# Will this change to a Trainium2 kernel pass its check?

The kernel runs 3 model parts in a row (beit, dsv2, gptneo) on the 8 cores of one Trainium2 chip. It is written with Tile and Bass and kept as a source tree under src/, which a build step joins into one file. The check builds it, runs it in the instruction-level simulator with the race detector on, and compares the outputs with a reference. The source before the change passes.

## The change

~~~diff
--- a/src/beit/stages.py
+++ b/src/beit/stages.py
@@ -45,10 +45,9 @@
     nc, tc, arena, c, s, t = k.nc, k.tc, k.arena, k.c, k.s, k.b
     done = {}
     with tc.tile_critical(name="beit_in", done=done):
-        nc.sync.wait_ge(s.pe, 1)
         sp = k.load(done, "dsv2.wqr", "dsv2.wqr")
         sp = stream.own(nc, s, done, dsv2_loads.own_tiles(k.d, k.ins, k.on_sp), k.d.wkvo, sp)
-        k.load(done, "beit.wo", "dsv2.grow", sp)
+        k.load(done, "beit.wo", "dsv2.lift", sp)
         warm(nc, arena, c, 5, 12)
         at = norm_in.run(nc, arena, c, t, s)
         done.update({(s.dve, at[2] - 1): [c.cols_a[:]], (s.dve, at[2]): [c.cols_b[:]]})
@@ -68,7 +67,7 @@
         with tc.tile_critical(name="beit_out", done=done):
             stream.behind(nc, t.mixr[:])
             k.load(done, "beit.wup", "beit.wdn")
-            warm(nc, arena, c, 6, 11)
+            warm(nc, arena, c, 6, 13)
             at = out_proj.project(nc, arena, c, t, s)
             warm(nc, arena, c, 6, 12)
             at = out_proj.norm(nc, arena, c, t, s, at)
--- a/src/common/order.py
+++ b/src/common/order.py
@@ -1,9 +1,9 @@
 ORDER = (
     "beit.x0", "beit.x1", "beit.x2", "beit.x3", "beit.wq", "beit.wk", "beit.wv", "beit.hank0", "beit.hank1",
-    "dsv2.wqr", "beit.wo", "beit.bor", "beit.lsr", "dsv2.cos", "dsv2.sin", "dsv2.grow",
+    "dsv2.wqr", "beit.wo", "beit.bor", "beit.lsr", "dsv2.cos", "dsv2.sin", "dsv2.grow", "dsv2.lift",
     "beit.wup", "beit.wdn",
     "dsv2.wg0",
-    "dsv2.lift", "gptneo.k0", "gptneo.k1", "dsv2.wo", "dsv2.wu0",
+    "gptneo.k0", "gptneo.k1", "dsv2.wo", "dsv2.wu0",
     "dsv2.wu4", "dsv2.wg2", "dsv2.wu2", "dsv2.wg1", "dsv2.wu1", "dsv2.sg1", "dsv2.su1", "dsv2.wd0", "dsv2.wd1", "dsv2.wd2", "dsv2.wd3",
     "gptneo.wk", "gptneo.wv",
     "gptneo.wq", "gptneo.v0", "gptneo.v1", "gptneo.wo",
--- a/src/dsv2/finish.py
+++ b/src/dsv2/finish.py
@@ -18,7 +18,7 @@
         nc.vector.wait_ge(*mark)
     return mark
 def add_up_on_pe(nc, arena, c, t, h, n, bank):
-    part, own, rows = {2: (t.yall2, t.y1n2, t.x2n[:, 2, 0:128]), 3: (t.yall3, t.y1n3, t.x2n[:, 2, 128:256])}[n]
+    part, own, rows = {1: (t.yall1, t.y1n1, t.x2n[:, 1, :]), 2: (t.yall2, t.y1n2, t.x2n[:, 2, 0:128]), 3: (t.yall3, t.y1n3, t.x2n[:, 2, 128:256])}[n]
     y = arena.bank(bank, part.shape[2])
     nc.vector.wait_ge(*h.mark("pe", accumulate(nc, y, ((c.eye[:], part[:, r, :]) for r in range(8)))))
     return h.mark("dve", nc.vector.tensor_tensor(own[:], y, rows, ALU.add))
--- a/src/dsv2/stages.py
+++ b/src/dsv2/stages.py
@@ -17,7 +17,7 @@
         done = {}
         with tc.tile_critical(name="dsv2_entry", done=done):
             nc.sync.wait_ge(s.pe, 3)
-            k.load(done, "dsv2.lift", "dsv2.wu0")
+            k.load(done, "gptneo.k0", "dsv2.wu0")
             warm(nc, arena, c, 1, 3)
             at = latents.norm(nc, arena, c, t, s)
             query.piece(nc, arena, t, 0)
@@ -43,20 +43,20 @@
                                  c.eye, c.ones, c.mask, *arena.banks])
         for n, (dst, src) in enumerate(zip((t.mix0, t.mix1, t.mix2, t.mix3), mix.sent(t))):
             gather(cc, n, dst[:], src[:])
-        gptneo.keys(k, 0)
+        for h in range(2):
+            gptneo.keys(k, h)
 def experts(k):
     nc, tc, arena, c, s, t = k.nc, k.tc, k.arena, k.c, k.s, k.d
     with tc.collective(replica_groups=EVERY, shared_outs=[x[:] for x in (*hidden.landed(t), t.ssall)], sems=5) as cc:
         done = {}
         with tc.tile_critical(name="dsv2_out", done=done):
-            warm(nc, arena, c, 3, 4)
+            warm(nc, arena, c, 3, 3)
             at = out_proj.run(nc, arena, c, t, s)
             done.update({(s.dve, 6): [t.xgs0[:]], (s.dve, 7): [t.xgs1[:]], (s.dve, 9): [t.xgs2[:]], (s.dve, 10): [t.xgs3[:]], (s.dve, 11): [t.x2T[:]]})
             settle(done, s, at, [t.wo, t.mix0, t.mix1, t.mix2, t.mix3, *landing(k), t.mine, t.resid, t.residg, c.cols_b, c.ones, c.eye,
                                  *[arena.banks[i] for i in (0, 1, 3, 4, 5)]])
         for n, (dst, src) in enumerate(zip(hidden.landed(t), out_proj.sent(t))):
             gather(cc, n, dst[:], src[:])
-        gptneo.keys(k, 1)
         done = {}
         with tc.tile_critical(name="dsv2_ss", done=done):
             at = out_proj.squares(nc, arena, c, t, s)
--- a/src/gptneo/stages.py
+++ b/src/gptneo/stages.py
@@ -31,20 +31,20 @@
         nc.vector.wait_ge(*of_q)
         nc.vector.wait_ge(*of_rst)
         of_qb = qkv.query(nc, arena, t, h)
-        summed1 = add_up(nc, d, h, d.yall1, 1)
         tile.fill(14)
         of_k, of_v = (qkv.project(nc, arena, t, h, s, name) for name in ("wk", "wv"))
         nc.vector.wait_ge(*of_k)
         of_prod = qkv.key(nc, arena, t, h)
         nc.vector.wait_ge(*of_v)
         of_vn = qkv.value(nc, arena, t, h)
+        summed1 = add_up_on_pe(nc, arena, c, d, h, 1, 0)
         k.tile = tile
-        for q in range(3):
+        for q in (1, 2):
             finish(done, tile.free[q], arena.banks[q])
         finish(done, tile.free[1], tile.sent(0))
         finish(done, tile.free[2], tile.sent(1))
-        finish(done, summed, d.yall0, d.y1n0, t.xb)
-        finish(done, summed1, d.yall1, d.y1n1, d.four, d.x2n)
+        finish(done, summed, d.yall0, d.y1n0, d.four, t.xb)
+        finish(done, summed1, d.yall1, d.y1n1, d.x2n, arena.banks[0])
         finish(done, of_rst, arena.banks[6])
         finish(done, of_qb, t.qb, t.qf, arena.banks[4])
         finish(done, of_prod, t.kn, t.prod, arena.banks[5])
~~~

## Review

The diff moves the sum of yall1 to the tensor engine path in src/gptneo/stages.py and hands tiles and banks to different finish marks. Starting from that hunk: which waits, banks and marks stand around add_up_on_pe(…, 1, 0)?

~~~text
$ cat -n src/gptneo/stages.py | sed -n '1,75p'
1	from src.common.counts import Counts, finish
2	from src.common.exchange import gather
3	from src.common.sems import settle
4	from src.dsv2.down import Rows
5	from src.dsv2.finish import add_up, add_up_on_pe
6	from src.gptneo import attention as mix
7	from src.gptneo import norm, out_proj, qkv, weights
8	def keys(k, h):
9	    nc, arena, c, s, t = k.nc, k.arena, k.c, k.s, k.g
10	    done = {}
11	    with k.tc.tile_critical(name=f"gptneo_keys{h}", done=done):
12	        at = weights.turn_keys(nc, arena, c, t, s, h)
13	        settle(done, s, at, [t.kp, c.eye, *[arena.banks[i] for i in weights.BANKS]])
14	def begin(k):
15	    nc, arena, c, s, t, d, h, done = k.nc, k.arena, k.c, k.s, k.g, k.d, Counts(k.s), {}
16	    with k.tc.tile_critical(name="gptneo_qkv", done=done):
17	        nc.scalar.preload_act_table_set("natural_log_exp_and_others")
18	        tile = Rows(nc, arena, d, h, 2)
19	        norm.bias(nc, c, t, h)
20	        of_x = norm.sum_up(nc, arena, c, t, d, h)
21	        tile.fill(3)
22	        total = norm.over_features(nc, arena, c, h, 5, t.xT, of_x)
23	        of_hg, of_sq = norm.centre(nc, arena, c, t, h, total)
24	        tile.fill(4)
25	        nc.tensor.wait_ge(*of_hg)
26	        of_q = qkv.project(nc, arena, t, h, s, "wq")
27	        var = norm.over_features(nc, arena, c, h, 6, t.sq, of_sq)
28	        of_rst = norm.root(nc, arena, c, t, h, var)
29	        out_proj.base(nc, c, t, h)
30	        summed = add_up(nc, d, h, d.yall0, 0)
31	        nc.vector.wait_ge(*of_q)
32	        nc.vector.wait_ge(*of_rst)
33	        of_qb = qkv.query(nc, arena, t, h)
34	        summed1 = add_up(nc, d, h, d.yall1, 1)
35	        tile.fill(14)
36	        of_k, of_v = (qkv.project(nc, arena, t, h, s, name) for name in ("wk", "wv"))
37	        nc.vector.wait_ge(*of_k)
38	        of_prod = qkv.key(nc, arena, t, h)
39	        nc.vector.wait_ge(*of_v)
40	        of_vn = qkv.value(nc, arena, t, h)
41	        k.tile = tile
42	        for q in range(3):
43	            finish(done, tile.free[q], arena.banks[q])
44	        finish(done, tile.free[1], tile.sent(0))
45	        finish(done, tile.free[2], tile.sent(1))
46	        finish(done, summed, d.yall0, d.y1n0, t.xb)
47	        finish(done, summed1, d.yall1, d.y1n1, d.four, d.x2n)
48	        finish(done, of_rst, arena.banks[6])
49	        finish(done, of_qb, t.qb, t.qf, arena.banks[4])
50	        finish(done, of_prod, t.kn, t.prod, arena.banks[5])
51	        finish(done, of_vn, t.vn, t.rst, arena.banks[7])
52	        settle(done, s, h.last(), [d.y16all, d.hid, d.wd, t.xT, t.cen, t.hg, t.sq, t.wq, t.wk, t.wv,
53	                                   c.eye, c.ones, c.cols_a, c.cols_b, c.eps5])
54	def attend(k):
55	    nc, arena, c, s, t, d, h, done = k.nc, k.arena, k.c, k.s, k.g, k.d, Counts(k.s), {}
56	    with k.tc.tile_critical(name="gptneo_mix", done=done):
57	        tile, tile.h = k.tile, h
58	        of_sc = mix.scores(nc, arena, c, t, h, lambda: tile.fill(1))
59	        of_p, of_diag = mix.softmax(nc, arena, c, t, h, of_sc)
60	        tile.fill(6)
61	        of_mix = mix.mix(nc, arena, c, t, h, s, of_p, of_diag)
62	        of_os = out_proj.share(nc, arena, t, h, s, of_mix)
63	        finish(done, add_up_on_pe(nc, arena, c, d, h, 2, 1), d.yall2, d.y1n2, arena.banks[1])
64	        finish(done, tile.free[3], tile.sent(1), arena.banks[3])
65	        finish(done, of_os, t.os)
66	        settle(done, s, h.last(), [t.qb, t.prod, t.kp, t.sT, t.small, t.pe, t.p, t.diag, t.pT, t.vp, t.vn, t.mix, t.wo, d.x2n, d.hid, d.wd,
67	                                   c.eye, c.eye32, c.ones32, *[arena.banks[i] for i in (4, 5, 6, 7)]])
68	def sent(k, cc):
69	    t = k.g
70	    gather(cc, 9, t.oall[:], t.os[:].rearrange("p t j -> p (t j)"))
71	def seed(k):
72	    out_proj.seed(k.nc, k.arena, k.c, k.g)
73	    return [k.g.xb, k.c.eye32, k.arena.banks[6], k.arena.banks[7]]
74	def output(k):
75	    arena, s, t, h, done = k.arena, k.s, k.g, Counts(k.s), {}
~~~

The hunk sums yall1 into bank 0 after qkv.value, while Rows from src/dsv2/down.py uses banks 0 to 2 in gptneo_qkv and its free[0] is handed out at line 43. From the import at line 4: which row tiles use bank 0, when is it drained, and does tile.fill(14) leave Rows writing there?

~~~text
$ cat -n src/dsv2/down.py | sed -n '1,60p'
1	import concourse.bass as bass
2	from concourse import mybir
3	from src.common.order import NUMBER
4	from src.common.pe import accumulate
5	from src.common.sems import RING
6	from src.dsv2.config import HID_TILES
7	ALU = mybir.AluOpType
8	def last_tokens(nc, arena, t, s, pid):
9	    out = arena.bank(4, 256)
10	    for part in ("wd0", "wd1", "wd2", "wd3"):
11	        load = NUMBER["dsv2." + part]
12	        nc.tensor.wait_ge(s.ring[load % RING], 16 * (load // RING + 1))
13	    for j in range(16):
14	        mm = accumulate(nc, out[:, j * 16:(j + 1) * 16],
15	                        ((t.wd[0:n, kk, j * 128:(j + 1) * 128], t.hid[0:n, kk, 368:384]) for kk, n in enumerate(HID_TILES)))
16	    mm.then_inc(s.pe, 1)
17	    nc.vector.wait_ge(s.pe, 1)
18	    nc.vector.tensor_copy(t.y16s[:], out.rearrange("p (j t) -> p j t", j=16)).then_inc(s.dve, 1)
19	    own = t.y16s[:, bass.ds(pid * 2, 2), :]
20	    nc.gpsimd.wait_ge(s.dve, 1)
21	    nc.gpsimd.tensor_tensor(own, own, t.x2T[:, :, 368:384], ALU.add).then_inc(s.pool, 1)
22	    return 1, 0, 1, 1
23	class Rows:
24	    def __init__(self, nc, arena, t, h, a):
25	        self.nc, self.arena, self.t, self.h, self.a = nc, arena, t, h, a
26	        self.todo = [(q, kk) for q in range(4) for kk in range(7)]
27	        self.free = []
28	    def fill(self, n=28):
29	        nc, t, h = self.nc, self.t, self.h
30	        for q, kk in self.todo[:n]:
31	            k, bank = HID_TILES[kk], self.arena.bank(q)
32	            mm = nc.tensor.matmul(bank, t.hid[0:k, kk, self.a * 128:(self.a + 1) * 128], self.features(t.wd[0:k, kk, :], q),
33	                                  start=kk == 0, stop=kk == 6)
34	            if kk == 6:
35	                nc.scalar.wait_ge(*h.mark("pe", mm))
36	                dst = self.features(self.sent()[:], q) if self.a < 2 else self.sent(q // 2)[:, :, q % 2 * 64:q % 2 * 64 + 64]
37	                self.free.append(h.mark("act", nc.scalar.copy(dst, bank if self.a < 2 else bank.rearrange("p (s c) -> p s c", s=8))))
38	        del self.todo[:n]
39	    def features(self, x, q):
40	        return x[:, q * 512:(q + 1) * 512] if self.a < 2 else x.rearrange("p (s n c) -> p n s c", s=8, n=4)[:, q, :, :]
41	    def sent(self, half=0):
42	        t = self.t
43	        return (t.ysrc0, t.ysrc1, (t.ysrc2, t.ysrc3)[half])[self.a]
~~~

Bank 0 takes the first seven products of Rows, filled by the calls of 3 and 4, and the scalar engine copies it out at line 37; fill(14) then covers q 1 and 2, so Rows does not write bank 0 again there. Those lines put no tensor-engine wait on free[0]. Which finish.py waits stand before the new sum, and what do the two versions read?

~~~text
$ cat -n src/dsv2/finish.py | sed -n '1,45p'
1	from concourse import mybir
2	from src.common.pe import accumulate, empty, turn
3	ALU = mybir.AluOpType
4	def residual_rows(nc, arena, c, t, s):
5	    blocks = [t.x2T[:, m, a * 128:(a + 1) * 128] for a in range(3) for m in range(2)]
6	    turn(nc, arena.bank(5), blocks[0:4], c.eye32).then_inc(s.pe, 1)
7	    turn(nc, arena.bank(6), blocks[4:6], c.eye32).then_inc(s.pe, 1)
8	    nc.vector.wait_ge(s.pe, 1)
9	    empty(nc, s, False, t.x2n[:, 0:2, :], arena.bank(5).rearrange("p (a c) -> p a c", a=2))
10	    nc.scalar.wait_ge(s.pe, 2)
11	    empty(nc, s, True, t.x2n[:, 2, :], arena.bank(6, 256))
12	    return 2, 1, 1, 0
13	def add_up(nc, t, h, part, a):
14	    four, own = t.four, (t.y1n0, t.y1n1, t.y1n2)[a]
15	    for out, x, y in ((four[:], part[:, 0:4, :], part[:, 4:8, :]), (four[:, 0:2, :], four[:, 0:2, :], four[:, 2:4, :]),
16	                      (four[:, 2, :], four[:, 0, :], t.x2n[:, a, :]), (own[:], four[:, 1, :], four[:, 2, :])):
17	        mark = h.mark("dve", nc.vector.tensor_tensor(out, x, y, ALU.add))
18	        nc.vector.wait_ge(*mark)
19	    return mark
20	def add_up_on_pe(nc, arena, c, t, h, n, bank):
21	    part, own, rows = {2: (t.yall2, t.y1n2, t.x2n[:, 2, 0:128]), 3: (t.yall3, t.y1n3, t.x2n[:, 2, 128:256])}[n]
22	    y = arena.bank(bank, part.shape[2])
23	    nc.vector.wait_ge(*h.mark("pe", accumulate(nc, y, ((c.eye[:], part[:, r, :]) for r in range(8)))))
24	    return h.mark("dve", nc.vector.tensor_tensor(own[:], y, rows, ALU.add))
~~~

The hazard of src/dsv2/down.py line 37 stays open: the new sum could overwrite bank 0 before the scalar copy has read it. From the import of norm at line 7 of src/gptneo/stages.py: which engine computes root, and which tensor-engine waits stand in over_features?

~~~text
$ cat -n src/gptneo/norm.py | sed -n '1,60p'
1	from concourse import mybir
2	from src.common.consts import first_column
3	from src.common.pe import accumulate
4	ALU = mybir.AluOpType
5	ACT = mybir.ActivationFunctionType
6	def over_tokens(cols, name):
7	    at = first_column(name)
8	    return cols[:, at:at + 16].unsqueeze(2).broadcast_to([128, 16, 16])
9	def bias(nc, c, t, h):
10	    at = first_column("gptneo_b_a")
11	    return h.mark("dve", nc.vector.tensor_copy(t.hg[:, :, 16], c.cols_b[:, at:at + 16]))
12	def sum_up(nc, arena, c, t, d, h):
13	    x = arena.bank(4, 256)
14	    nc.vector.wait_ge(*h.mark("pe", accumulate(nc, x, ((c.eye[:], d.y16all[:, r, :]) for r in range(8)))))
15	    return h.mark("dve", nc.vector.tensor_copy(t.xT[:], x.rearrange("p (k t) -> p k t", k=16)))
16	def over_features(nc, arena, c, h, bank, x, ready):
17	    nc.tensor.wait_ge(*ready)
18	    return h.mark("pe", accumulate(nc, arena.bank(bank, 16), ((c.ones[:], x[:, k, :]) for k in range(16))))
19	def centre(nc, arena, c, t, h, total):
20	    nc.vector.wait_ge(*total)
21	    sums = arena.bank(5, 16).unsqueeze(1).broadcast_to([128, 16, 16])
22	    nc.vector.wait_ge(*h.mark("dve", nc.vector.scalar_tensor_tensor(t.cen[:], sums, -1.0 / 2048, t.xT[:], ALU.mult, ALU.add)))
23	    of_hg = h.mark("dve", nc.vector.tensor_tensor(t.hg[:, :, 0:16], t.cen[:], over_tokens(c.cols_b, "gptneo_g_a"), ALU.mult))
24	    return of_hg, h.mark("dve", nc.vector.tensor_tensor(t.sq[:], t.cen[:], t.cen[:], ALU.mult))
25	def root(nc, arena, c, t, h, var):
26	    nc.scalar.wait_ge(*var)
27	    nc.scalar.wait_ge(*h.mark("act", nc.scalar.activation(t.rst[:], arena.bank(6, 16), ACT.Ln, bias=c.eps5[:], scale=1.0 / 2048)))
28	    return h.mark("act", nc.scalar.activation(t.rst[:], t.rst[:], ACT.Exp, scale=-0.5))
~~~

src/gptneo/norm.py lines 26-28 put root on the scalar engine, after the bank 0 copy of fill(4), and the vector engine waits for it at stages.py line 32; finish.py line 23 gives the tensor engine no wait of its own. From the hunk's qkv.project: does anything in project, query, key or value make the tensor engine wait past that copy?

~~~text
$ cat -n src/gptneo/qkv.py | sed -n '1,50p'
1	from concourse import mybir
2	from src.common.order import NUMBER
3	from src.common.pe import accumulate
4	from src.common.sems import RING
5	from src.gptneo.config import SCALE
6	ALU = mybir.AluOpType
7	BANKS = {"wq": 4, "wk": 5, "wv": 7}
8	def project(nc, arena, t, h, s, name):
9	    w, load = getattr(t, name), NUMBER["gptneo." + name]
10	    nc.tensor.wait_ge(s.ring[load % RING], 16 * (load // RING + 1))
11	    for n in range(2):
12	        mm = accumulate(nc, arena.bank(BANKS[name])[:, n * 17:n * 17 + 17], ((w[:, k, n * 128:(n + 1) * 128], t.hg[:, k, :]) for k in range(16)))
13	    return h.mark("pe", mm)
14	def parts(arena, t, name):
15	    x = arena.bank(BANKS[name], 34).rearrange("p (n t) -> p n t", n=2)
16	    return x[:, :, 0:16], x[:, :, 16:17].broadcast_to([128, 2, 16]), t.rst[:].unsqueeze(1).broadcast_to([128, 2, 16])
17	def pairs(x):
18	    return x[:].rearrange("p (n t) -> p n t", n=2)
19	def query(nc, arena, t, h):
20	    x, bias, rst = parts(arena, t, "wq")
21	    nc.vector.wait_ge(*h.mark("dve", nc.vector.scalar_tensor_tensor(pairs(t.qf), x, SCALE, rst, ALU.mult, ALU.mult)))
22	    return h.mark("dve", nc.vector.scalar_tensor_tensor(pairs(t.qb), bias, SCALE, pairs(t.qf), ALU.mult, ALU.add))
23	def rooted(nc, arena, t, h, name, out):
24	    x, bias, rst = parts(arena, t, name)
25	    nc.vector.wait_ge(*h.mark("dve", nc.vector.tensor_tensor(pairs(out), x, rst, ALU.mult)))
26	    return h.mark("dve", nc.vector.tensor_tensor(pairs(out), pairs(out), bias, ALU.add))
27	def key(nc, arena, t, h):
28	    nc.vector.wait_ge(*rooted(nc, arena, t, h, "wk", t.kn))
29	    return h.mark("dve", nc.vector.tensor_tensor(t.prod[:], t.kn[:], t.qb[:], ALU.mult))
30	def value(nc, arena, t, h):
31	    return rooted(nc, arena, t, h, "wv", t.vn)
~~~

No: in src/gptneo/qkv.py line 10 is a wait on a ring semaphore, and lines 19-31 wait on the vector engine. Following the names accumulate and Counts from finish.py line 2 and stages.py line 1: do these helpers add a hidden wait on the tensor engine?

~~~text
$ grep -rnE '^(class|def|    def) |wait_ge|matmul|return|then_inc' src/common
src/common/warm.py:1:def warm(nc, arena, c, bank, n):
src/common/warm.py:3:        nc.tensor.matmul(arena.bank(bank), c.ones[:], c.eye[:].unsqueeze(1).broadcast_to([128, 4, 128]), start=True, stop=True)
src/common/arena.py:16:class Arena:
src/common/arena.py:17:    def __init__(self, nc):
src/common/arena.py:22:    def place(self, name, region, at, shape, dtype=BF16):
src/common/arena.py:28:        return self.nc.alloc_sbuf_tensor_at(name, list(shape), dtype, offset=BASE + first + at)
src/common/arena.py:29:    def bank(self, i, cols=512, rows=P):
src/common/arena.py:30:        return self.banks[i][0:rows, 0:cols]
src/common/arena.py:31:    def bank16(self, i):
src/common/arena.py:32:        return self.banks[i][:, :].bitcast(BF16)
src/common/arena.py:33:class Names:
src/common/arena.py:34:    def __init__(self, arena, table):
src/common/stream.py:3:def issue(nc, s, loads, done, first, last, at=0):
src/common/stream.py:8:            nc.sync.wait_ge(s.ring[n % RING], 16 * (n // RING))
src/common/stream.py:9:        nc.sync.dma_start(dst, src).then_inc(s.ring[n % RING], 16)
src/common/stream.py:10:        nc.sync.nop().then_inc(s.sp, 1)
src/common/stream.py:12:    return at + len(numbers)
src/common/stream.py:13:def behind(nc, x):
src/common/stream.py:15:def own(nc, s, done, pairs, tensor, at):
src/common/stream.py:17:        nc.sync.dma_start(dst, src).then_inc(s.own, 16)
src/common/stream.py:18:    nc.sync.nop().then_inc(s.sp, 1)
src/common/stream.py:20:    return at + 1
src/common/counts.py:1:class Counts:
src/common/counts.py:3:    def __init__(self, s):
src/common/counts.py:6:    def mark(self, engine, inst):
src/common/counts.py:8:        inst.then_inc(self.sems[engine], 1)
src/common/counts.py:9:        return self.sems[engine], self.at[engine]
src/common/counts.py:10:    def last(self):
src/common/counts.py:11:        return tuple(self.at[name] for name in self.ENGINES)
src/common/counts.py:12:def finish(done, mark, *tensors):
src/common/consts.py:26:def first_column(name):
src/common/consts.py:31:                return at
src/common/consts.py:34:def build(nc, c):
src/common/consts.py:48:def load_columns(nc, c, s, ins):
src/common/consts.py:52:            nc.sync.dma_start(rows[at:at + n, :], ins[key][:].rearrange("(k p) -> k p", p=P)).then_inc(sem, 16)
src/common/consts.py:54:def load_first(nc, c, s, ins):
src/common/consts.py:56:        nc.scalar.dma_start(c.first[:, n, :], ins[key][:].rearrange("(p k) -> p k", k=8)).then_inc(s.first, 16)
src/common/consts.py:57:def turn_columns(nc, arena, c, s, group, bank):
src/common/consts.py:60:    nc.tensor.wait_ge(sem, 16 * len(COLUMNS[group]))
src/common/consts.py:61:    nc.tensor.transpose(arena.bank16(bank)[:, 0:n], rows[0:n, :], c.eye[0:n, 0:n]).then_inc(s.pe, 1)
(82 lines in all)
~~~

The next link is where yall1, ysrc2, x2n, y1n1 and the eye are placed and given types, since the sum and the pending copy touch them. From those names in the hunk: which offsets and types do the declarations give?

~~~text
$ grep -rnE 'yall1|x2n|y1n1|ysrc[01]|\bfour\b|\beye\b.*(=|bf|BF)|"lift"|"grow"|kp\b' src
src/gptneo/stages.py:13:        settle(done, s, at, [t.kp, c.eye, *[arena.banks[i] for i in weights.BANKS]])
src/gptneo/stages.py:34:        summed1 = add_up(nc, d, h, d.yall1, 1)
src/gptneo/stages.py:47:        finish(done, summed1, d.yall1, d.y1n1, d.four, d.x2n)
src/gptneo/stages.py:66:        settle(done, s, h.last(), [t.qb, t.prod, t.kp, t.sT, t.small, t.pe, t.p, t.diag, t.pT, t.vp, t.vn, t.mix, t.wo, d.x2n, d.hid, d.wd,
src/gptneo/plan.py:3:    "gptneo.kp": ("raw", 0, [128, 2, 16, 128], BF16),
src/gptneo/attention.py:12:        mm = nc.tensor.matmul(sT[:, n:n + 1], t.kp[:, n // 16, n % 16, :], t.qb[:, n:n + 1], start=True, stop=True)
src/gptneo/weights.py:12:        turn(nc, tp, (t.kp[:, h, 4 * n + i, :] for i in range(4)), c.eye).then_inc(s.pe, 1)
src/gptneo/weights.py:14:        empty(nc, s, n % 2 == 1 or h, t.kp[:, h, 4 * n:4 * n + 4, :], tp[:, 0:512].rearrange("p (b s) -> p b s", b=4))
src/gptneo/out_proj.py:30:            mm = nc.tensor.matmul(out[b], t.oall[:, r, b * 128:(b + 1) * 128], c.eye[:], start=False, stop=r == 7)
src/gptneo/loads.py:6:        for name, w, key in (("k", t.kp, "gptneo_k_past"), ("v", t.vp, "gptneo_v_past")):
src/common/warm.py:3:        nc.tensor.matmul(arena.bank(bank), c.ones[:], c.eye[:].unsqueeze(1).broadcast_to([128, 4, 128]), start=True, stop=True)
src/common/consts.py:6:    "const.eye": ("const", 0, [P, P], BF16),
src/common/consts.py:38:    g.affine_select(c.eye[:], c.ones[:], [[-1, P]], ALU.is_equal, 0.0, base=0, channel_multiplier=1)
src/beit/stages.py:61:    land = [t.mixr, *mlp.landing(t), t.yall0, t.yall1, t.yall2, t.yall3, *dsv2.landing(k), k.d.rall, k.d.wkv]
src/beit/stages.py:92:            for p, y in enumerate((t.ysrc0, t.ysrc1, t.ysrc2, t.ysrc3)):
src/beit/stages.py:96:            scatter(cc, 3 + p, flat((t.yall0, t.yall1, t.yall2, t.yall3)[p]), flat((t.ysrc0, t.ysrc1, t.ysrc2, t.ysrc3)[p]))
src/beit/stages.py:110:        settle(done, s, at, [t.yall0, t.yall1, t.yall2, t.yall3, t.x1bT, t.sq, k.d.wkv, k.d.small,
src/beit/plan.py:34:    "beit.yall1": ("up", 20480, [128, 8, 2, 64], BF16),
src/beit/plan.py:38:    "beit.ysrc0": ("down", 8192, [128, 8, 2, 64], BF16),
src/beit/plan.py:39:    "beit.ysrc1": ("down", 10240, [128, 8, 2, 64], BF16),
src/beit/finish.py:13:    y, part, ks = arena.bank(SUM[p], 128), (t.yall0, t.yall1, t.yall2, t.yall3)[p], slice(2 * p, 2 * p + 2)
src/dsv2/stages.py:69:        settle(done, s, at, [t.x2T, t.x2n, c.eye32, arena.banks[5], arena.banks[6]])
src/dsv2/stages.py:111:    src = (t.ysrc0, t.ysrc1, t.ysrc2, t.ysrc3)[n]
src/dsv2/stages.py:114:    return t.yall0, t.yall1, t.yall2, t.yall3
src/dsv2/stages.py:117:    own, out = (t.y1n0, t.y1n1, t.y1n2, t.y1n3)[n], (t.y1all0, t.y1all1, t.y1all2, t.y1all3)[n]
src/dsv2/stages.py:127:        settle(done, s, h.last(), [t.yall3, t.x2n, t.y1n3, *seeded, c.eye, c.ones, arena.banks[0], arena.banks[2]])
src/dsv2/down.py:43:        return (t.ysrc0, t.ysrc1, (t.ysrc2, t.ysrc3)[half])[self.a]
src/dsv2/plan.py:61:    "dsv2.x2n": ("act", 5376, [128, 3, 256], F32),
src/dsv2/plan.py:75:    "dsv2.ysrc0": ("early", 13312, [128, 2048], BF16),
src/dsv2/plan.py:76:    "dsv2.ysrc1": ("early", 17408, [128, 2048], BF16),
src/dsv2/plan.py:80:    "dsv2.yall1": ("gate", 4096, [128, 8, 256], BF16),
src/dsv2/plan.py:88:    "dsv2.four": ("up", 12288, [128, 4, 256], F32),
src/dsv2/plan.py:91:    "dsv2.y1n1": ("gate", 25600, [128, 256], BF16),
src/dsv2/finish.py:9:    empty(nc, s, False, t.x2n[:, 0:2, :], arena.bank(5).rearrange("p (a c) -> p a c", a=2))
src/dsv2/finish.py:11:    empty(nc, s, True, t.x2n[:, 2, :], arena.bank(6, 256))
src/dsv2/finish.py:14:    four, own = t.four, (t.y1n0, t.y1n1, t.y1n2)[a]
src/dsv2/finish.py:15:    for out, x, y in ((four[:], part[:, 0:4, :], part[:, 4:8, :]), (four[:, 0:2, :], four[:, 0:2, :], four[:, 2:4, :]),
src/dsv2/finish.py:16:                      (four[:, 2, :], four[:, 0, :], t.x2n[:, a, :]), (own[:], four[:, 1, :], four[:, 2, :])):
src/dsv2/finish.py:21:    part, own, rows = {2: (t.yall2, t.y1n2, t.x2n[:, 2, 0:128]), 3: (t.yall3, t.y1n3, t.x2n[:, 2, 128:256])}[n]
src/dsv2/attention.py:9:        nc.tensor.matmul(out[:, q], c.eye[:], c.mask[:], start=False, stop=False)
(41 lines in all)
~~~

The first grep was cut at 40 of 82 lines: Counts.mark shows only an increment at src/common/counts.py line 8, and accumulate in pe.py was not reached. The second showed yall1 at gate 4096 and y1n1 at gate 25600, apart from each other. From the import at finish.py line 2: does accumulate contain a wait?

~~~text
$ grep -rnE . src/common/pe.py
1:def accumulate(nc, out, terms):
2:    terms = list(terms)
3:    for i, (w, x) in enumerate(terms):
4:        mm = nc.tensor.matmul(out, w, x, start=i == 0, stop=i == len(terms) - 1)
5:    return mm
6:def turn(nc, out, blocks, eye):
7:    at = 0
8:    for block in blocks:
9:        rows = block.shape[0]
10:        last = nc.tensor.transpose(out[0:block.shape[1], at:at + rows], block, eye[0:rows, 0:rows])
11:        at += rows
12:    return last
13:def empty(nc, s, on_act, dst, src):
14:    if on_act:
15:        return nc.scalar.copy(dst, src).then_inc(s.act, 1)
16:    return nc.vector.tensor_copy(dst, src).then_inc(s.dve, 1)
~~~

The two greps left two more hazards of the diff without their lines: dsv2.lift is loaded earlier, and the wait on the tensor count before dsv2.wqr is gone. From names in the hunk of src/beit/stages.py: which bytes do dsv2.lift and dsv2.wqr occupy, and which tiles of plan.py share those regions?

~~~text
$ cat -n src/dsv2/plan.py | sed -n '1,80p'
1	from src.common.arena import BF16, F32
2	TABLE = {
3	    "dsv2.wqr": ("raw", 0, [128, 16, 384], BF16),
4	    "dsv2.wkv": ("raw", 12288, [128, 8, 576], BF16),
5	    "dsv2.wkvo": ("raw", 21504, [128, 2, 576], BF16),
6	    "dsv2.wkvs": ("raw", 23808, [128, 576], BF16),
7	    "dsv2.wqc": ("attn", 0, [128, 8, 512], BF16),
8	    "dsv2.lift": ("attn", 17408, [128, 4, 512], BF16),
9	    "dsv2.wo": ("attn", 21504, [128, 16, 256], BF16),
10	    "dsv2.wg": ("gate", 0, [128, 16, 880], BF16),
11	    "dsv2.wu": ("up", 0, [128, 16, 880], BF16),
12	    "dsv2.wd": ("down", 0, [128, 7, 2048], BF16),
13	    "dsv2.half": ("act", 2048, [128, 3, 384], F32),
14	    "dsv2.halfo": ("act", 2048, [128, 576], F32),
15	    "dsv2.gown": ("const", 9984, [128, 2], F32),
16	    "dsv2.mine": ("const", 10016, [128, 4], F32),
17	    "dsv2.qtab": ("const", 3200, [128, 384], F32),
18	    "dsv2.cs": ("const", 4736, [128, 3, 128], BF16),
19	    "dsv2.kcs": ("const", 5504, [64, 128], BF16),
20	    "dsv2.cst": ("const", 7296, [128, 2, 96], BF16),
21	    "dsv2.tab": ("const", 7680, [128, 384], BF16),
22	    "dsv2.town": ("const", 8448, [128, 64], BF16),
23	    "dsv2.grow": ("const", 8960, [1, 384], BF16),
24	    "dsv2.gates": ("const", 5760, [128, 2, 384], BF16),
25	    "dsv2.lsrc": ("const", 7296, [128, 5, 64], BF16),
26	    "dsv2.latn": ("const", 7936, [64, 512], BF16),
27	    "dsv2.krot": ("const", 8960, [64, 2, 64], BF16),
28	    "dsv2.ktmp": ("const", 9216, [64, 2, 64], F32),
29	    "dsv2.small": ("const", 9728, [128, 64], F32),
30	    "dsv2.hT0": ("attn", 8192, [128, 8, 2, 64], BF16),
31	    "dsv2.hT1": ("attn", 10240, [128, 8, 2, 64], BF16),
32	    "dsv2.hT2": ("attn", 12288, [128, 8, 2, 64], BF16),
33	    "dsv2.hT3": ("attn", 14336, [128, 8, 2, 64], BF16),
34	    "dsv2.rall": ("act", 0, [1, 8, 64], F32),
35	    "dsv2.rq": ("act", 2048, [128, 384], F32),
36	    "dsv2.lat": ("early", 8192, [128, 8, 5, 64], BF16),
37	    "dsv2.mix0": ("early", 13312, [128, 8, 256], BF16),
38	    "dsv2.mix1": ("early", 17408, [128, 8, 128], BF16),
39	    "dsv2.mix2": ("early", 19456, [128, 8, 256], BF16),
40	    "dsv2.mix3": ("early", 23552, [128, 8, 128], BF16),
41	    "dsv2.resid": ("early", 25600, [128, 6, 2, 64], BF16),
42	    "dsv2.qn": ("early", 27648, [128, 2, 384], BF16),
43	    "dsv2.qr": ("early", 29184, [128, 2, 384], BF16),
44	    "dsv2.kn": ("early", 30720, [128, 2, 384], BF16),
45	    "dsv2.v": ("early", 32256, [128, 3, 256], BF16),
46	    "dsv2.pt": ("early", 33792, [128, 2, 3, 384], BF16),
47	    "dsv2.p": ("early", 38400, [128, 3, 384], BF16),
48	    "dsv2.latv": ("act", 2048, [128, 4, 384], BF16),
49	    "dsv2.mixs0": ("act", 5120, [128, 256], BF16),
50	    "dsv2.mixs1": ("act", 5632, [128, 128], BF16),
51	    "dsv2.mixs2": ("act", 5888, [128, 256], BF16),
52	    "dsv2.mixs3": ("act", 6400, [128, 128], BF16),
53	    "dsv2.x2T": ("raw", 24576, [128, 2, 384], F32),
54	    "dsv2.residg": ("act", 6656, [128, 2, 384], BF16),
55	    "dsv2.xgs0": ("early", 35328, [128, 256], BF16),
56	    "dsv2.xgs1": ("early", 35840, [128, 256], BF16),
57	    "dsv2.xgs2": ("early", 36352, [128, 128], BF16),
58	    "dsv2.xgs3": ("early", 36608, [128, 128], BF16),
59	    "dsv2.sq": ("early", 36864, [128, 2, 384], BF16),
60	    "dsv2.ssrow": ("early", 38400, [1, 384], F32),
61	    "dsv2.x2n": ("act", 5376, [128, 3, 256], F32),
62	    "dsv2.x0": ("raw", 8192, [128, 8, 256], BF16),
63	    "dsv2.x1": ("raw", 12288, [128, 8, 256], BF16),
64	    "dsv2.x2": ("raw", 16384, [128, 8, 128], BF16),
65	    "dsv2.x3": ("raw", 18432, [128, 8, 128], BF16),
66	    "dsv2.xg0": ("early", 0, [128, 8, 384], BF16),
67	    "dsv2.xg1": ("early", 6144, [128, 8, 384], BF16),
68	    "dsv2.ssall": ("early", 40960, [8, 384], F32),
69	    "dsv2.rst": ("early", 27648, [128, 384], F32),
70	    "dsv2.rstg": ("early", 29184, [128, 2, 384], F32),
71	    "dsv2.t1": ("early", 32256, [128, 2, 384], F32),
72	    "dsv2.t2": ("early", 35328, [128, 2, 384], F32),
73	    "dsv2.sil": ("early", 38400, [128, 2, 384], BF16),
74	    "dsv2.hid": ("act", 0, [128, 7, 384], BF16),
75	    "dsv2.ysrc0": ("early", 13312, [128, 2048], BF16),
76	    "dsv2.ysrc1": ("early", 17408, [128, 2048], BF16),
77	    "dsv2.ysrc2": ("early", 21504, [128, 8, 128], BF16),
78	    "dsv2.ysrc3": ("early", 23552, [128, 8, 128], BF16),
79	    "dsv2.yall0": ("gate", 0, [128, 8, 256], BF16),
80	    "dsv2.yall1": ("gate", 4096, [128, 8, 256], BF16),
~~~

Those two load hazards also need the block they are issued in, which is the first hunk of src/beit/stages.py. From that hunk: what runs before the removed wait, and which engine meets it?

~~~text
$ cat -n src/beit/stages.py | sed -n '22,84p'
22	        done.update({(s.sp, 10): [c.rows_a[:], c.rows_b[:]], (s.act, 1): [c.first[:]]})
23	    with k.tc.tile_critical(name="pid_dve", done={(s.dve, 1): []}):
24	        k.on_dve = nc.vector.partition_id()
25	        nc.vector.nop().then_inc(s.dve, 1)
26	    consts.build(nc, c)
27	    done = {}
28	    with k.tc.tile_critical(name="own", done=done):
29	        out_proj.choose(nc, c, t, s, k.on_dve)
30	        dsv2.choose(k)
31	        done.update({(s.dve, 2): [t.sel[:], c.eye[:]], (s.dve, 4): [d.mine[:]]})
32	def vectors(k):
33	    arena, c, s, t, done = k.arena, k.c, k.s, k.b, {}
34	    with k.tc.tile_critical(name="beit_vec", done=done):
35	        at = out_proj.vectors(k.nc, arena, c, t, s)
36	        settle(done, s, at, [t.lsa, t.lsr, t.bls, c.cols_a, c.ones, arena.banks[3]])
37	def own_rows(k):
38	    nc, s, t, done = k.nc, k.s, k.b, {}
39	    with k.tc.tile_critical(name="beit_own", done=done):
40	        out_proj.own_rows(nc, k.arena, t).then_inc(s.pe, 1)
41	        k.pid = nc.gpsimd.partition_id()
42	        nc.gpsimd.nop().then_inc(s.pool, 1)
43	        done.update({(s.pe, 1): [t.sel[:], t.x[:], k.arena.banks[5][:]], (s.pool, 1): []})
44	def attention(k):
45	    nc, tc, arena, c, s, t = k.nc, k.tc, k.arena, k.c, k.s, k.b
46	    done = {}
47	    with tc.tile_critical(name="beit_in", done=done):
48	        nc.sync.wait_ge(s.pe, 1)
49	        sp = k.load(done, "dsv2.wqr", "dsv2.wqr")
50	        sp = stream.own(nc, s, done, dsv2_loads.own_tiles(k.d, k.ins, k.on_sp), k.d.wkvo, sp)
51	        k.load(done, "beit.wo", "dsv2.grow", sp)
52	        warm(nc, arena, c, 5, 12)
53	        at = norm_in.run(nc, arena, c, t, s)
54	        done.update({(s.dve, at[2] - 1): [c.cols_a[:]], (s.dve, at[2]): [c.cols_b[:]]})
55	        at = qkv.run(nc, arena, c, t, s, at)
56	        at = mix.run(nc, arena, c, t, s, at)
57	        settle(done, s, at, [t.x, t.h, t.hT, t.stats, t.aggr, t.small, t.wq, t.wk, t.wv, t.qT, t.kT, t.v, t.p, t.pt, t.mixT, t.hank,
58	                             t.gb, c.eye, c.flip, c.ones, c.first, c.rows_a, c.rows_b, c.eps6, *arena.banks])
59	def feed_forward(k):
60	    nc, tc, arena, c, s, t = k.nc, k.tc, k.arena, k.c, k.s, k.b
61	    land = [t.mixr, *mlp.landing(t), t.yall0, t.yall1, t.yall2, t.yall3, *dsv2.landing(k), k.d.rall, k.d.wkv]
62	    with tc.collective(replica_groups=EVERY, shared_outs=[x[:] for x in land], sems=15) as cc:
63	        scatter(cc, 0, t.mixr[:], t.mixT[:], "R p (S c) -> S p R c")
64	        own_rows(k)
65	        vectors(k)
66	        dsv2.fold_query(k)
67	        done = {}
68	        with tc.tile_critical(name="beit_out", done=done):
69	            stream.behind(nc, t.mixr[:])
70	            k.load(done, "beit.wup", "beit.wdn")
71	            warm(nc, arena, c, 6, 11)
72	            at = out_proj.project(nc, arena, c, t, s)
73	            warm(nc, arena, c, 6, 12)
74	            at = out_proj.norm(nc, arena, c, t, s, at)
75	            done.update({(s.act, at[1] - 1): [t.hs0[:]], (s.dve, at[2] - 1): [t.hs1[:]], (s.act, at[1]): [t.hs2[:]], (s.dve, at[2]): [t.hs3[:]]})
76	            at = out_proj.turn_residual(nc, arena, c, t, s, at)
77	            settle(done, s, at, [t.mixr, t.wo, t.lsa, t.bor, t.x1, t.stats, t.aggr, t.small, t.hn, t.x1bT, t.bls, c.eye, c.eye32, c.halves, c.ones,
78	                                 c.cols_a, c.eps6, *[arena.banks[i] for i in (0, 2, 3, 4, 5, 6, 7)]])
79	        for p, (dst, src) in enumerate(zip(mlp.landing(t), (t.hs0, t.hs1, t.hs2, t.hs3))):
80	            gather(cc, (1, 2, 13, 14)[p], flat(dst), src[:].rearrange("p k c -> p (k c)"), hold=p == 3)
81	        dsv2.tables(k)
82	        dsv2.fold_own(k)
83	        gather(cc, 12, k.d.wkv[:], k.d.wkvs[:])
84	        done = {}
~~~

accumulate, at src/common/pe.py lines 1-5, has matmuls with no wait, so bank 0 is written by the new sum with no tensor-engine wait on the copy at down.py line 37. src/dsv2/plan.py lines 8 and 3 place lift at attn 17408 and wqr at raw 0. From this: does the race detector in lib judge an order by semaphores or by time?

~~~text
$ grep -rnE '[Rr]ace.?(detect|condition)|happens.before|vector.clock' lib/concourse
(library or docs, not printed)
~~~

The earlier load goes into attn 17408 up to 21504 and the wqr load into raw 0 up to 12288, from the offsets in src/dsv2/plan.py lines 3 and 8. From the region names raw and attn there: which tiles of beit, and of the other plans, lie in these bytes?

~~~text
$ grep -rnE '"(raw|attn)", *[0-9]+|"(raw|attn)": ' src
src/gptneo/plan.py:3:    "gptneo.kp": ("raw", 0, [128, 2, 16, 128], BF16),
src/gptneo/plan.py:4:    "gptneo.vp": ("raw", 8192, [128, 2, 16, 128], BF16),
src/gptneo/plan.py:5:    "gptneo.wq": ("raw", 16384, [128, 16, 256], BF16),
src/gptneo/plan.py:6:    "gptneo.wk": ("attn", 0, [128, 16, 256], BF16),
src/gptneo/plan.py:7:    "gptneo.wv": ("attn", 8192, [128, 16, 256], BF16),
src/gptneo/plan.py:8:    "gptneo.wo": ("attn", 16384, [128, 2, 2048], BF16),
src/common/arena.py:10:    "attn": (95744, 29696),
src/common/arena.py:11:    "raw": (125440, 30720),
src/beit/plan.py:49:    "beit.yrow2": ("raw", 27648, [128, 1024], BF16),
src/dsv2/plan.py:3:    "dsv2.wqr": ("raw", 0, [128, 16, 384], BF16),
src/dsv2/plan.py:4:    "dsv2.wkv": ("raw", 12288, [128, 8, 576], BF16),
src/dsv2/plan.py:5:    "dsv2.wkvo": ("raw", 21504, [128, 2, 576], BF16),
src/dsv2/plan.py:6:    "dsv2.wkvs": ("raw", 23808, [128, 576], BF16),
src/dsv2/plan.py:7:    "dsv2.wqc": ("attn", 0, [128, 8, 512], BF16),
src/dsv2/plan.py:8:    "dsv2.lift": ("attn", 17408, [128, 4, 512], BF16),
src/dsv2/plan.py:9:    "dsv2.wo": ("attn", 21504, [128, 16, 256], BF16),
src/dsv2/plan.py:30:    "dsv2.hT0": ("attn", 8192, [128, 8, 2, 64], BF16),
src/dsv2/plan.py:31:    "dsv2.hT1": ("attn", 10240, [128, 8, 2, 64], BF16),
src/dsv2/plan.py:32:    "dsv2.hT2": ("attn", 12288, [128, 8, 2, 64], BF16),
src/dsv2/plan.py:33:    "dsv2.hT3": ("attn", 14336, [128, 8, 2, 64], BF16),
src/dsv2/plan.py:53:    "dsv2.x2T": ("raw", 24576, [128, 2, 384], F32),
src/dsv2/plan.py:62:    "dsv2.x0": ("raw", 8192, [128, 8, 256], BF16),
src/dsv2/plan.py:63:    "dsv2.x1": ("raw", 12288, [128, 8, 256], BF16),
src/dsv2/plan.py:64:    "dsv2.x2": ("raw", 16384, [128, 8, 128], BF16),
src/dsv2/plan.py:65:    "dsv2.x3": ("raw", 18432, [128, 8, 128], BF16),
~~~

The first grep did not show how the detector judges order. The second put lift at attn 17408 and wqr at raw 0; in the printed plans no beit tile lies in attn and one, yrow2, lies in raw at 27648. Bank 0 is closed by finish on summed1 in the change, but no tensor-engine wait on free[0] stands before the sum. Does the run report a race between the scalar copy and the new sum?

## Verdict

1. The change sums yall1 on the tensor engine into bank 0 (src/gptneo/stages.py, after qkv.value) instead of on the vector engine in d.four.
2. Bank 0 first holds q 0 of Rows. fill(3) and fill(4) issue its seven products; the scalar engine waits for the last and copies the bank out (src/dsv2/down.py lines 35-37, free[0]). Before, fill(14) wrote banks 1 and 2, and free[0] was given for bank 0 at the end of the block (stages.py line 43).
3. After fill(4) the tensor engine waits for of_hg and of_sq, vector marks from centre, which precedes fill(4), and for ring counts (src/gptneo/qkv.py line 10). accumulate (src/common/pe.py lines 1-5) and add_up_on_pe (src/dsv2/finish.py lines 21-24) add no tensor wait. The vector wait for of_rst (stages.py line 32) follows the copy, but holds the vector engine, not the tensor engine. The new sum overwrites bank 0 with no order against the copy's read.
4. The yall1 and y1n1 tiles are apart (gate 4096 and 25600), and the copy reaches the vector engine through root, so dropping free[0] is harmless by itself.
5. Open: the earlier lift load and the removed wait before wqr. The printed placements show no beit tile on those bytes; ring counts after the move, the moved keys and the detector's rule were not read. Step 3 weighs most and likely fires as a data race.

Forecast: data race.

## The check

~~~text
tile_stack_beit_dsv2_gptneo.py: 47 modules, 1872 lines
E   concourse.bass_interp.WorkerRaceCondition: Worker process crashed during simulation: 1 (exit code 1), 3 (exit code 1), 7 (exit code 1)
E   Worker 1 raised bass_rust.PsumBankConflict: PSUM bank conflict (core 0): PE WRITE(bank0) and the earlier Activation READ(bank0) both use PSUM bank 0, partitions 0-31, and nothing orders them: the earlier instruction is Activation instruction #114 and engine PE is only synchronized with Activation instructions through #113. Two engines may not access one 2048-byte PSUM bank within the same 32-partition quadrant at the same time, reads included and whether or not their bytes overlap (here partitions 0-127 on Activation and 0-127 on PE): the bank is one single-ported RAM per partition and the hardware does not arbitrate. On trn2 the NEFF runs to completion and NRT reports TRAINIUM_NC_ERROR_TYPE_PSUM_COLLISION (NRT_EXEC_COMPLETED_WITH_ERR, code 1004), a colliding read can return corrupted data and a colliding Activation or DVE write is mostly dropped; measured for every pairing of a PE write, an Activation read or write and a DVE read or write in one block, clean across quadrants and across banks. Order the two with a semaphore wait, or put them on different banks. (neuron-cc's sched
E   Prior Instruction I-2579 : ACT TensorCopy wait:S[act]>=110 out=[dt.bfloat16@timed_kernel/dsv2.ysrc2_238_set:[[1024, 128], [128, 8], [1, 64]]] in=[dt.float32@bank0_set:[[512, 128], [1, 512]]]  update:S[act]++1 layer=timed_kernel
E   Current Instruction I-2743 :  PE Matmult wait:S[DMAHOSTGEN3_88]>=128 out=[dt.float32@bank0_set:[[512, 128], [1, 256]]] in=[dt.bfloat16@timed_kernel/dsv2.yall1_241_set:[[2048, 128], [1, 256]], dt.bfloat16@timed_kernel/const.eye_94_set:[[128, 128], [1, 128]]] start_tensor_calc=True stop_tensor_calc=False tile_size=(128, 128) tile_position=(0, 0)  layer=timed_kernel
E   Prior READ AP: PhysicalAccessPattern(ap=[[512, 128], [1, 512]], offset=0, dtype=dt.float32, dynamic_ap_info=None, memref='bank0', memsetref='bank0_set', shape_register=None, bass_ap=None)
E   Current WRITE AP: PhysicalAccessPattern(ap=[[512, 128], [1, 256]], offset=0, dtype=dt.float32, dynamic_ap_info=None, memref='bank0', memsetref='bank0_set', shape_register=None, bass_ap=None)
E   Prior Instruction Traceback:
E     File "test_sim_stack_beit_dsv2_gptneo.py", line 1161, in test_tile_stack_beit_dsv2_gptneo
E       _rtest()
E     File "test_sim_stack_beit_dsv2_gptneo.py", line 867, in test_tile_stack_beit_dsv2_gptneo
E       _ret = tile_stack_beit_dsv2_gptneo_kernel(tc, ins, outs)
E     File "src/main.py:6, in tile_stack_beit_dsv2_gptneo_kernel
E       schedule__run(tc, ins, outs)
E     File "src/schedule.py:41, in schedule__run
E       gptneo_stages__begin(k)
E     File "src/gptneo/stages.py:24, in gptneo_stages__begin
E       tile.fill(4)
E     File "src/dsv2/down.py:37, in fill
E       self.free.append(h.mark("act", nc.scalar.copy(dst, bank if self.a < 2 else bank.rearrange("p (s c) -> p s c", s=8))))
E   Current Instruction Traceback:
E     File "test_sim_stack_beit_dsv2_gptneo.py", line 1161, in test_tile_stack_beit_dsv2_gptneo
E       _rtest()
E     File "test_sim_stack_beit_dsv2_gptneo.py", line 867, in test_tile_stack_beit_dsv2_gptneo
E       _ret = tile_stack_beit_dsv2_gptneo_kernel(tc, ins, outs)
E     File "src/main.py:6, in tile_stack_beit_dsv2_gptneo_kernel
E       schedule__run(tc, ins, outs)
E     File "src/schedule.py:41, in schedule__run
E       gptneo_stages__begin(k)
E     File "src/gptneo/stages.py:40, in gptneo_stages__begin
E       summed1 = dsv2_finish__add_up_on_pe(nc, arena, c, d, h, 1, 0)
E     File "src/dsv2/finish.py:23, in dsv2_finish__add_up_on_pe
E       nc.vector.wait_ge(*h.mark("pe", common_pe__accumulate(nc, y, ((c.eye[:], part[:, r, :]) for r in range(8)))))
E     File "src/common/pe.py:4, in common_pe__accumulate
E       mm = nc.tensor.matmul(out, w, x, start=i == 0, stop=i == len(terms) - 1)
E   (The other workers' errors are in this exception's `raised`, and on stderr.)
1 failed
~~~

## Finding the cause

The run named the scalar copy's read of bank 0 and the first matmul of the new sum as a PsumBankConflict, ordered by nothing. tile.free[0] is the mark of exactly that copy, appended at src/dsv2/down.py line 37. Is a tensor-engine wait for that mark, placed just before the sum, enough for the kernel to pass?

The message PsumBankConflict names a tensor-engine write to bank 0 against an earlier scalar-engine read of the same bank. The read is the copy at src/dsv2/down.py line 37, issued by tile.fill(4) at src/gptneo/stages.py line 24. The write is the first matmul of accumulate, reached from add_up_on_pe(nc, arena, c, d, h, 1, 0) at stages.py line 40. The tensor engine knows of scalar instructions through #113, and the copy is #114. Between the two, the tensor engine waits for vector marks from before the copy and for DMA counts, and the wait for of_rst at line 32 holds the vector engine. The change set this off by moving the sum of yall1 from add_up on the vector engine to bank 0 within the same block.

~~~diff
--- a/src/gptneo/stages.py
+++ b/src/gptneo/stages.py
@@ -37,6 +37,7 @@
         of_prod = qkv.key(nc, arena, t, h)
         nc.vector.wait_ge(*of_v)
         of_vn = qkv.value(nc, arena, t, h)
+        nc.tensor.wait_ge(*tile.free[0])
         summed1 = add_up_on_pe(nc, arena, c, d, h, 1, 0)
         k.tile = tile
         for q in (1, 2):
~~~

The conflict on bank 0 should be gone, since the tensor engine then waits for scalar copy #114 before it writes. The kernel likely passes; the moved loads and key turns were not followed to the end and remain the main doubt.

~~~text
tile_stack_beit_dsv2_gptneo.py: 47 modules, 1873 lines
Relative error of output 0 in the simulator: 3.510e-03
Relative error of output 1 in the simulator: 5.922e-03
Relative error of output 2 in the simulator: 6.524e-03
1 passed
~~~

## Why

In src/gptneo/stages.py the change moved the sum of yall1 from add_up on the vector engine to add_up_on_pe in bank 0. The scalar copy issued by tile.fill(4) reads that bank (src/dsv2/down.py line 37). The wait for of_rst, which follows the copy, holds the vector engine, so nothing ordered the tensor engine's first matmul of the sum after the copy's read. The first run raised PsumBankConflict for this pair. The only edit, nc.tensor.wait_ge(*tile.free[0]) before the sum, then let the check pass.

In these runs, the tensor-engine sum into bank 0 failed with nothing ordering it after the scalar copy and passed with a tensor-engine wait on free[0]; the source before the change summed yall1 on the vector engine, outside bank 0.

Read before the verdict: src/gptneo/stages.py:1-75, src/dsv2/down.py:1-60, src/dsv2/finish.py:1-45, src/gptneo/norm.py:1-60, src/gptneo/qkv.py:1-50, src/dsv2/plan.py:1-80, src/beit/stages.py:22-84.
